# Will this change to a Trainium2 kernel pass its check?

The kernel runs 3 model parts in a row (ast, sdxl, stablelm) on the 8 cores of one Trainium2 chip. It is written with Tile and Bass and kept as a source tree under src/, which a build step joins into one file. The check builds it, runs it in the instruction-level simulator with the race detector on, and compares the outputs with a reference. The source before the change passes.

## The change

~~~diff
--- a/src/ast/attention.py
+++ b/src/ast/attention.py
@@ -1,11 +1,10 @@
 from src.ast import config as cfg
-from src.common import heads, products, qkv
+from src.common import heads, products, qkv, rows
 from src.common.banks import Banks
 from src.common.gathered import Gathered
 from src.common.heads import HIGH, LOW
 from src.common.products import Job
 from src.common.norm import normalize, turn
-from src.common.project import add_rows
 from src.common.section import Section
 from src.common.shapes import CORES, PART
 from src.common.units import Attention, Unit
@@ -23,8 +22,8 @@
         jobs = [Job(weight, columns[j], bank, lambda token, j=j: made.update({j: token})) for j, bank in enumerate((4, 6, 2))]
         products.run(s, banks, source.group, jobs, products.halves(cfg.COLS))
         env.stream.signal()
-        keys = [qkv.key(s, banks, 4, rows, slot, made[0], cols.col("b_k", i, rows)) for slot, rows in enumerate((LOW, HIGH))]
-        queries = [qkv.query(s, banks, 6, rows, unit, half, made[1], cols.col("b_q", i, rows)) for unit, rows, half in ((0, LOW, 0), (1, LOW, 1), (2, HIGH, None))]
+        keys = [qkv.key(s, banks, 4, part, slot, made[0], cols.col("b_k", i, part)) for slot, part in enumerate((LOW, HIGH))]
+        queries = [qkv.query(s, banks, 6, part, unit, half, made[1], cols.col("b_q", i, part)) for unit, part, half in ((0, LOW, 0), (1, LOW, 1), (2, HIGH, None))]
         banks.release(4, 2, *keys)
         banks.release(6, 2, *queries)
         units = [Unit(u, slot, outs[u], (queries[u],), (keys[slot],), ()) for u, slot in enumerate((0, 0, 1))]
@@ -45,7 +44,7 @@
     whole = env.tile(f"a{i}.mf")[:].rearrange("e r h t -> e r (h t)")
     middle = env.tile(f"a{i}.ms")[:].rearrange("e (j h) t -> e j (h t)", h=2)
     wof, wos = env.tile(f"a{i}.wof"), env.tile(f"a{i}.wos")
-    terms = [(whole[:, r, :], wof[:, r, :]) for r in range(CORES)]
-    terms += [(middle[:, j, :], wos[:, j, :]) for j in range(CORES // 2)]
-    add_rows(env, env.tile("a.x")[:], terms, env.tile("a.bo")[:, i, :])
+    early = [(whole[:, r, :], wof[:, r, :]) for r in range(CORES)]
+    late = [(middle[:, j, :], wos[:, j, :]) for j in range(CORES // 2)]
+    rows.project(env, f"a{i}_out", env.tile("a.x")[:], early, late, env.tile("a.bo")[:, i, :])
 
--- a/src/ast/plan.py
+++ b/src/ast/plan.py
@@ -8,13 +8,13 @@
 WAVES = (3, 3)
 def layer(i):
     a = f"a{i}"
-    early = ("setup", "a0.qkv")[i]
+    first, attn, mlp = (("setup", "a0.qkv", "a0.qkv"), ("a0.up", "a0.up", "a1.qkv"))[i]
     return [
-        Buffer(f"{a}.wqkv", [PART, cfg.COLS, 6 * HEAD], BF16, early, f"{a}.qkv"),
-        Buffer(f"{a}.wof", [HEAD, CORES, cfg.WIDTH], BF16, f"{a}.qkv", f"{a}.out"),
-        Buffer(f"{a}.wos", [HEAD, CORES // 2, cfg.WIDTH], BF16, f"{a}.qkv", f"{a}.out"),
-        Buffer(f"{a}.wup", [PART, cfg.COLS, cfg.HIDDEN * PART], BF16, f"{a}.qkv", f"{a}.up"),
-        Buffer(f"{a}.wdown", [PART, cfg.HIDDEN, cfg.WIDTH], BF16, f"{a}.qkv", f"{a}.up"),
+        Buffer(f"{a}.wqkv", [PART, cfg.COLS, 6 * HEAD], BF16, first, f"{a}.qkv"),
+        Buffer(f"{a}.wof", [HEAD, CORES, cfg.WIDTH], BF16, attn, f"{a}.out"),
+        Buffer(f"{a}.wos", [HEAD, CORES // 2, cfg.WIDTH], BF16, attn, f"{a}.out"),
+        Buffer(f"{a}.wup", [PART, cfg.COLS, cfg.HIDDEN * PART], BF16, mlp, f"{a}.up"),
+        Buffer(f"{a}.wdown", [PART, cfg.HIDDEN, cfg.WIDTH], BF16, mlp, f"{a}.up"),
         Buffer(f"{a}.n1", [SHARD, cfg.WIDTH], BF16, f"{a}.norm", f"{a}.norm"),
         *gathered.buffers(f"{a}.1", cfg.COLS, SHARD, f"{a}.norm", f"{a}.qkv"),
         *(Buffer(f"{a}.mu{u}", [HEAD, CORES, HALF], BF16, f"{a}.qkv", f"{a}.out") for u in range(2 * cfg.WHOLE + 1)),
@@ -33,8 +33,8 @@
         Buffer("a.bdown", [1, cfg.LAYERS, cfg.WIDTH], BF16, "setup", "a1.sum"),
         Buffer("a.xin", [SHARD, cfg.WIDTH], BF16, "setup", "setup"),
         Buffer("a.x", [SHARD, cfg.WIDTH], F32, "setup", "a1.sum"),
-        Buffer("y0", [SHARD, cfg.WIDTH], BF16, "a1.sum", "s.attn"),
-        Buffer("y0.all", [SHARD, CORES, cfg.WIDTH], BF16, "s.norm", "s.out"),
+        Buffer("y0", [SHARD, cfg.WIDTH], BF16, "a1.sum", "a.publish"),
+        Buffer("y0.all", [SHARD, CORES, cfg.WIDTH], BF16, "a.publish", "s.cross"),
         *(b for i in range(cfg.LAYERS) for b in layer(i)),
     ]
 
--- a/src/common/project.py
+++ b/src/common/project.py
@@ -1,15 +1,5 @@
-from src.common.matmul import Wide, accumulate
-from src.common.shapes import ALU, F32, PART, SHARD, even_pieces
+from src.common.matmul import Wide
+from src.common.shapes import SHARD
 def weights_first(env, weight, cols, depth, moving, pieces=2, size=4 * SHARD):
     return Wide(env, cols.stop - cols.start, pieces, size).fill(lambda k: weight[:, k, cols], moving, depth)
-def add_rows(env, x, terms, bias):
-    for start, size in even_pieces(x.shape[1], 1024):
-        cuts = even_pieces(size, 512)
-        out = Wide(env, SHARD, len(cuts), cuts[0][1])
-        for i, (at, n) in enumerate(cuts):
-            cols = slice(start + at, start + at + n)
-            pairs = [(lhs, rows[:, cols]) for lhs, rows in terms]
-            pairs.append((env.tile("ones")[:1, :SHARD], bias[:, cols]))
-            accumulate(env, out.piece(i), pairs)
-            env.nc.vector.tensor_tensor(out=x[:, cols], in0=x[:, cols], in1=out.piece(i), op=ALU.add)
 
--- /dev/null
+++ b/src/common/rows.py
@@ -0,0 +1,16 @@
+from src.common.banks import Banks
+from src.common.section import Section
+from src.common.shapes import ALU, SHARD, even_pieces
+def project(env, name, x, early, late, bias):
+    cuts = even_pieces(x.shape[1], 512)
+    with Section(env, name) as s:
+        banks = Banks(env)
+        outs = [banks.flat(i)[:SHARD, :size] for i, (_, size) in enumerate(cuts)]
+        first = [(env.tile("ones")[:1, :SHARD], bias), *early]
+        for out, (at, size) in zip(outs, cuts):
+            s.accumulate(out, [(lhs, rows[:, at : at + size]) for lhs, rows in first], stop=False, mark=False)
+        for out, (at, size) in zip(outs, cuts):
+            made = s.accumulate(out, [(lhs, rows[:, at : at + size]) for lhs, rows in late], start=False)
+            here = x[:, at : at + size]
+            s.do("dve", env.nc.vector.tensor_tensor, out=here, in0=here, in1=out, op=ALU.add, needs=(made,))
+
--- a/src/schedule.py
+++ b/src/schedule.py
@@ -1,7 +1,7 @@
 STAGES = (
     ["setup", "a0.norm", "a.vectors", "a0.qkv", "a0.attn", "s.vectors", "a0.out", "a0.mnorm", "a0.up", "a0.down", "a0.sum"]
     + ["a1.norm", "s.memory", "a1.qkv", "a1.attn", "l.vectors", "a1.out", "a1.mnorm", "a1.up", "a1.down", "l.tables", "a1.sum"]
-    + ["s.norm", "a.publish", "s.qkv", "s.attn", "s.out", "s.cross", "s.cout", "s.mnorm", "s.up", "s.down", "s.sum"]
+    + ["s.norm", "s.qkv", "s.attn", "s.out", "a.publish", "s.cross", "s.cout", "s.mnorm", "s.up", "s.down", "s.sum"]
     + ["l.norm", "s.publish", "l.qkv", "l.attn", "l.out", "l.end"]
 )
 FIRST, LAST = STAGES[0], STAGES[-1]
--- a/src/sdxl/attention.py
+++ b/src/sdxl/attention.py
@@ -1,10 +1,9 @@
-from src.common import heads, products, qkv
+from src.common import heads, products, qkv, rows
 from src.common.banks import Banks
 from src.common.gathered import Gathered
 from src.common.heads import HIGH, LOW
 from src.common.products import Job
 from src.common.norm import normalize, turn
-from src.common.project import add_rows
 from src.common.section import Section
 from src.common.shapes import CORES, HEAD, PART
 from src.common.units import Attention, Unit
@@ -25,9 +24,9 @@
             return Job(weight, slice(j * PART, j * PART + rows), bank, lambda token: made.update({j: token}))
         products.run(s, banks, source.group, [job(0, 4), job(1, 6), job(2, 2)], products.halves(cfg.COLS))
         env.stream.signal()
-        keys = [qkv.key(s, banks, bank, rows, slot, made[j]) for slot, (j, bank, rows) in enumerate(((0, 4, LOW), (0, 4, HIGH), (2, 2, LOW)))]
+        keys = [qkv.key(s, banks, bank, part, slot, made[j]) for slot, (j, bank, part) in enumerate(((0, 4, LOW), (0, 4, HIGH), (2, 2, LOW)))]
         places = ((1, 6, LOW, 0), (1, 6, LOW, 1), (1, 6, HIGH, 0), (1, 6, HIGH, 1), (2, 2, HIGH, None))
-        queries = [qkv.query(s, banks, bank, rows, unit, half, made[j]) for unit, (j, bank, rows, half) in enumerate(places)]
+        queries = [qkv.query(s, banks, bank, part, unit, half, made[j]) for unit, (j, bank, part, half) in enumerate(places)]
         banks.release(4, 2, keys[1])
         banks.release(6, 2, queries[3])
         banks.release(2, 2, keys[2], queries[4])
@@ -44,14 +43,14 @@
 def send(env):
     outs = [env.tile(f"s.mu{u}") for u in range(len(UNIT_SLOTS))]
     whole, middle = env.tile("s.mf"), env.tile("s.ms")
-    places = [(whole[rows, :, half, :], outs[2 * i + half][:]) for i, rows in enumerate((LOW, HIGH)) for half in (0, 1)]
+    places = [(whole[part, :, half, :], outs[2 * i + half][:]) for i, part in enumerate((LOW, HIGH)) for half in (0, 1)]
     env.exchange.swap([places, [(middle[:], outs[4][:])]])
 def out(env):
     heads.clear_maxima(env)
     whole = env.tile("s.mf")[:].rearrange("e r h t -> e r (h t)")
     middle = env.tile("s.ms")[:].rearrange("e (j h) t -> e j (h t)", h=2)
     wof, wos = env.tile("s.wof"), env.tile("s.wos")
-    terms = [(whole[:, r, :], wof[:, r, :]) for r in range(CORES)]
-    terms += [(middle[:, j, :], wos[:, j, :]) for j in range(CORES // 2)]
-    add_rows(env, env.tile("s.x")[:], terms, env.tile("s.bo")[:])
+    early = [(whole[:, r, :], wof[:, r, :]) for r in range(CORES)]
+    late = [(middle[:, j, :], wos[:, j, :]) for j in range(CORES // 2)]
+    rows.project(env, "s_out", env.tile("s.x")[:], early, late, env.tile("s.bo")[:])
 
--- a/src/sdxl/cross.py
+++ b/src/sdxl/cross.py
@@ -1,6 +1,6 @@
-from src.common.matmul import Wide, accumulate
+from src.common import rows
+from src.common.matmul import accumulate
 from src.common.norm import normalize, turn
-from src.common.project import add_rows
 from src.common.shapes import ALU, AXIS, BF16, F32, HEAD, PART, SHARD
 from src.common.heads import HIGH, LOW, SCALE
 from src.common.softmax import exponential, negated_max
@@ -56,14 +56,14 @@
     nc, weights, rinv, mixed = env.nc, env.tile("s.cp"), env.tile("s.crinv"), env.tile("s.cmix")
     for first in range(0, 2 * PAIRS, 2 * PER):
         out = env.arena.psum("wide", [PART, 2, 512], F32)
-        rows = out[:SHARD, :, : PER * (HEAD + 1)].rearrange("p i (j e) -> p i j e", e=HEAD + 1)
+        sums = out[:SHARD, :, : PER * (HEAD + 1)].rearrange("p i (j e) -> p i j e", e=HEAD + 1)
         for j in range(2 * PER):
             m, o = divmod(first + j, 2)
-            nc.tensor.matmul(rows[:, j // PER, j % PER, :], lhsT=weights[:, o, m, :], rhs=value(env, first + j), start=True, stop=True)
+            nc.tensor.matmul(sums[:, j // PER, j % PER, :], lhsT=weights[:, o, m, :], rhs=value(env, first + j), start=True, stop=True)
         inverse = rinv[:, first : first + 2 * PER].rearrange("p (i j) -> p i j", i=2)[:, :, :, None]
-        nc.vector.reciprocal(inverse, rows[:, :, :, HEAD:])
+        nc.vector.reciprocal(inverse, sums[:, :, :, HEAD:])
         dst = mixed[:, first : first + 2 * PER, :].rearrange("p (i j) e -> p i j e", i=2)
-        nc.vector.tensor_tensor(out=dst, in0=rows[:, :, :, :HEAD], in1=inverse.to_broadcast(dst.shape), op=ALU.mult)
+        nc.vector.tensor_tensor(out=dst, in0=sums[:, :, :, :HEAD], in1=inverse.to_broadcast(dst.shape), op=ALU.mult)
     flat, columns = mixed[:].rearrange("p n e -> p (n e)"), env.tile("s.cm")
     for first, copy in ((0, nc.vector.tensor_copy), (PER, nc.scalar.copy)):
         turned = env.arena.psum("one", [PART, PER, SHARD], BF16)
@@ -78,7 +78,8 @@
     weigh(env)
     mix(env)
 def out(env):
-    columns, weight = env.tile("s.cm"), env.tile("s.wco")
-    add_rows(env, env.tile("s.x")[:], [(columns[:, k, :], weight[:, k, :]) for k in range(cfg.COLS)], env.tile("s.bco")[:])
-assert Wide and cfg.MEM == PART
+    columns, weight, half = env.tile("s.cm"), env.tile("s.wco"), cfg.COLS // 2
+    terms = [(columns[:, k, :], weight[:, k, :]) for k in range(cfg.COLS)]
+    rows.project(env, "s_cross_out", env.tile("s.x")[:], terms[:half], terms[half:], env.tile("s.bco")[:])
+assert cfg.MEM == PART
 
--- a/src/sdxl/plan.py
+++ b/src/sdxl/plan.py
@@ -38,8 +38,8 @@
         *cross(),
         Buffer("s.x", [SHARD, cfg.WIDTH], F32, "s.norm", "s.sum"),
         Buffer("s.wqkv", [PART, cfg.COLS, 3 * cfg.MINE], BF16, "a1.qkv", "s.qkv"),
-        Buffer("s.wof", [PART, CORES, cfg.WIDTH], BF16, "a1.qkv", "s.out"),
-        Buffer("s.wos", [HEAD, CORES // 2, cfg.WIDTH], BF16, "a1.qkv", "s.out"),
+        Buffer("s.wof", [PART, CORES, cfg.WIDTH], BF16, "s.qkv", "s.out"),
+        Buffer("s.wos", [HEAD, CORES // 2, cfg.WIDTH], BF16, "s.qkv", "s.out"),
         Buffer("s.wgate", [PART, cfg.COLS, cfg.HIDDEN * PART], BF16, "s.attn", "s.up"),
         Buffer("s.wup", [PART, cfg.COLS, cfg.HIDDEN * PART], BF16, "s.attn", "s.up"),
         Buffer("s.wdown", [PART, cfg.HIDDEN, cfg.WIDTH], BF16, "s.attn", "s.up"),
~~~

## Review

The change rewrites the output projections around Section and Banks, moves a.publish after s.out and shifts buffer lifetimes. The new rows.project calls s.accumulate with stop, start and mark and s.do with needs. What do those methods in src/common/section.py do with dependencies, start and stop?

~~~text
$ cat -n src/common/section.py | sed -n '1,70p'
1	ENGINES = ("pe", "act", "dve", "pool")
2	class Token:
3	    def __init__(self, engine, value):
4	        self.engine, self.value = engine, value
5	class Semaphores:
6	    def __init__(self, env, sets=2):
7	        self.sets = [{e: env.tc.alloc_semaphore(f"section{i}_{e}") for e in ENGINES} for i in range(sets)]
8	        self.turn = 0
9	    def take(self):
10	        self.turn += 1
11	        return self.sets[self.turn % len(self.sets)]
12	class Section:
13	    def __init__(self, env, name):
14	        self.env, self.name, self.sems = env, name, env.semaphores.take()
15	        nc = env.nc
16	        self.queues = {"pe": nc.tensor, "act": nc.scalar, "dve": nc.vector, "pool": nc.gpsimd}
17	        self.count, self.seen, self.early = dict.fromkeys(ENGINES, 0), {}, {}
18	        self.used = {e: {} for e in ENGINES}
19	        self.unmarked = False
20	    def __enter__(self):
21	        self.done = {}
22	        self.body = self.env.tc.tile_critical(name=self.name, done=self.done)
23	        self.body.__enter__()
24	        return self
25	    def __exit__(self, *error):
26	        assert error[0] or not self.unmarked, f"{self.name}: the last matmul does not count"
27	        for engine in ENGINES:
28	            tiles = [t for name, t in self.used[engine].items() if name not in self.early]
29	            if self.count[engine]:
30	                self.done.setdefault((self.sems[engine], self.count[engine]), []).extend(t[:] for t in tiles)
31	        for tile, tokens in self.early.values():
32	            for token in tokens:
33	                self.done.setdefault((self.sems[token.engine], token.value), []).append(tile[:])
34	        return self.body.__exit__(*error)
35	    def finish(self, tile, *tokens):
36	        self.early[tile[:].tensor.name] = (tile, tokens)
37	    def finish_all(self, token, *tiles):
38	        for tile in tiles:
39	            self.finish(tile, token)
40	    def need(self, engine, *tokens):
41	        for token in tokens:
42	            if token is not None and self.seen.get((engine, token.engine), 0) < token.value:
43	                self.queues[engine].wait_ge(self.sems[token.engine], token.value)
44	                self.seen[engine, token.engine] = token.value
45	    def touch(self, engine, aps):
46	        for ap in aps:
47	            name = getattr(getattr(ap, "tensor", None), "name", None)
48	            if name in self.env.arena.by_tensor:
49	                self.used[engine][name] = self.env.arena.by_tensor[name]
50	    def mark(self, engine, instruction):
51	        instruction.then_inc(self.sems[engine], 1)
52	        self.count[engine] += 1
53	        return Token(engine, self.count[engine])
54	    def do(self, engine, call, *args, needs=(), **kwargs):
55	        if engine == "pool" and self.count[engine]:
56	            needs = (*needs, Token(engine, self.count[engine]))
57	        self.need(engine, *needs)
58	        self.touch(engine, (*args, *kwargs.values()))
59	        return self.mark(engine, call(*args, **kwargs))
60	    def matmul(self, out, lhs, rhs, start=True, stop=True, needs=(), mark=False):
61	        self.need("pe", *needs)
62	        self.touch("pe", (out, lhs, rhs))
63	        instruction = self.env.nc.tensor.matmul(out, lhsT=lhs, rhs=rhs, start=start, stop=stop)
64	        self.unmarked = not mark
65	        return self.mark("pe", instruction) if mark else None
66	    def accumulate(self, out, pairs, needs=(), start=True, stop=True, mark=True):
67	        last, token = len(pairs) - 1, None
68	        for i, (lhs, rhs) in enumerate(pairs):
69	            token = self.matmul(out, lhs, rhs, start and i == 0, stop and i == last, needs if i == 0 else (), mark and i == last)
70	        return token
~~~

rows.project builds a Banks object and takes banks.flat(i) for each cut. Which PSUM memory does Banks hold, what does flat return, and how does release work?

~~~text
$ cat -n src/common/banks.py | sed -n '1,19p'
1	from src.common.shapes import F32, PART
2	TILES = ((0, 2), (2, 2), (4, 2), (6, 2))
3	COLUMNS = 512
4	class Banks:
5	    def __init__(self, env):
6	        self.tiles = [(first, count, env.arena.banks(first, [PART, count, COLUMNS], F32)) for first, count in TILES]
7	        self.free = [()] * 8
8	    def view(self, bank, count=1):
9	        for first, n, tile in self.tiles:
10	            if first <= bank and bank + count <= first + n:
11	                return tile[:, bank - first : bank - first + count, :]
12	        raise AssertionError((bank, count))
13	    def flat(self, bank):
14	        return self.view(bank)[:, 0, :]
15	    def needs(self, bank, count=1):
16	        return [token for i in range(bank, bank + count) for token in self.free[i]]
17	    def release(self, bank, count, *tokens):
18	        for i in range(bank, bank + count):
19	            self.free[i] = tokens
~~~

banks.py showed four fixed tiles of two banks each, all taken from the arena when Banks is built. Buffer lifetimes in the plans are moved by the change. How does src/common/arena.py place buffers and PSUM tiles?

~~~text
$ cat -n src/common/arena.py | sed -n '1,52p'
1	from src.common.shapes import F32
2	ALIGN = 64
3	class Buffer:
4	    def __init__(self, name, shape, dtype, first, last):
5	        self.name, self.shape, self.dtype = name, shape, dtype
6	        self.first, self.last = first, last
7	        size = 4 if dtype == F32 else 2
8	        for n in shape[1:]:
9	            size *= n
10	        self.bytes = -(-size // ALIGN) * ALIGN
11	        self.offset = None
12	def place(buffers, stages):
13	    number = {s: i for i, s in enumerate(stages)}
14	    spans = {b.name: (number[b.first], number[b.last]) for b in buffers}
15	    done, top = [], 0
16	    for b in sorted(buffers, key=lambda b: (spans[b.name][0] - spans[b.name][1], -b.bytes)):
17	        lo, hi = spans[b.name]
18	        busy = sorted((o.offset, o.offset + o.bytes) for o in done if spans[o.name][0] <= hi and lo <= spans[o.name][1])
19	        at = 0
20	        for start, end in busy:
21	            if at + b.bytes <= start:
22	                break
23	            at = max(at, end)
24	        b.offset = at
25	        done.append(b)
26	        top = max(top, at + b.bytes)
27	    return top
28	class Arena:
29	    def __init__(self, tc, stack, buffers, stages, limit):
30	        used = place(buffers, stages)
31	        assert used <= limit, f"SBUF plan takes {used} of {limit} bytes per partition"
32	        self.used, self.buffers, self.live = used, {b.name: b for b in buffers}, {}
33	        assert len(self.buffers) == len(buffers)
34	        self.by_tensor, self.turn = {}, dict.fromkeys(GROUPS, 0)
35	        self.pool = stack.enter_context(tc.sbuf_pool(name="arena", bufs=1))
36	        self.psum_pool = stack.enter_context(tc.psum_pool(name="banks", bufs=1))
37	    def known(self, tile):
38	        self.by_tensor[tile[:].tensor.name] = tile
39	        return tile
40	    def tile(self, name):
41	        if name not in self.live:
42	            b = self.buffers[name]
43	            self.live[name] = self.known(self.pool.tile(b.shape, b.dtype, name=name.replace(".", "_"), offset=b.offset))
44	        return self.live[name]
45	    def banks(self, first, shape, dtype=F32):
46	        return self.known(self.psum_pool.tile(shape, dtype, name=f"bank{first}", offset=first * BANK_BYTES))
47	    def psum(self, group, shape, dtype=F32):
48	        firsts = GROUPS[group]
49	        self.turn[group] += 1
50	        return self.banks(firsts[self.turn[group] % len(firsts)], shape, dtype)
51	BANK_BYTES = 2048
52	GROUPS = {"wide": (0, 2), "one": (4, 5, 6, 7)}
~~~

arena.py showed that place packs buffers by first and last stage, with no use check in those lines. The change moves a.publish in the stage list. How does src/schedule.py order the stages against loads, and does it check buffer lifetimes?

~~~text
$ cat -n src/schedule.py | sed -n '1,20p'
1	STAGES = (
2	    ["setup", "a0.norm", "a.vectors", "a0.qkv", "a0.attn", "s.vectors", "a0.out", "a0.mnorm", "a0.up", "a0.down", "a0.sum"]
3	    + ["a1.norm", "s.memory", "a1.qkv", "a1.attn", "l.vectors", "a1.out", "a1.mnorm", "a1.up", "a1.down", "l.tables", "a1.sum"]
4	    + ["s.norm", "a.publish", "s.qkv", "s.attn", "s.out", "s.cross", "s.cout", "s.mnorm", "s.up", "s.down", "s.sum"]
5	    + ["l.norm", "s.publish", "l.qkv", "l.attn", "l.out", "l.end"]
6	)
7	FIRST, LAST = STAGES[0], STAGES[-1]
8	def run(env, layers):
9	    work, loads = {}, {}
10	    for layer_loads, layer_stages in layers:
11	        work.update(layer_stages(env))
12	        for name, make in layer_loads(env):
13	            loads.setdefault(env.arena.buffers[name].first, []).append((name, make))
14	    assert set(work) == set(STAGES) - {"setup"} | ({"setup"} & set(work)), set(work) ^ set(STAGES)
15	    for stage in STAGES:
16	        before = env.stream.signals
17	        with env.nc.named_scope(stage):
18	            work[stage]()
19	            for name, make in loads.get(stage, ()):
20	                env.stream.load(name.replace(".", "_"), make(), env.stream.signals if env.stream.signals > before else 0)
~~~

schedule.py showed that loads are issued after the work of a stage, at the first stage of the buffer. A Section alternates two semaphore sets, so new sections shift which one is reused. Nothing printed so far says how Tile treats overlapping offsets and done lists. Which pages and lines in docs/ speak of critical blocks, done and offset?

~~~text
$ grep -rnE 'critical|done=|offset=' docs
(library or docs, not printed)
~~~

The grep showed lines on critical sections in docs/trainium-docs/programming-models/02-tile.md, from line 118 on. What do those lines say of counts, done and reuse?

~~~text
$ cat -n docs/trainium-docs/programming-models/02-tile.md | sed -n '114,176p'
(library or docs, not printed)
~~~

Of a semaphore listed in done, the reference lines said that its values count from the entry of the section, that Tile adds its entry count to the body's own wait_ge, and that increments are held back until the section before has made all of its own; that bears on the shared sets. Which lines of src/ open a Section, signal the stream, take banks, or use a gather, swap or the sync queue?

~~~text
$ grep -rnE 'Section\(env|stream\.signal|Banks\(env|\.swap\(|\.gather\(|nc\.sync|queue\.|psum\(|sem_|wait_|no_sync|barrier|tile_critical' src
src/sdxl/cross.py:24:        out = env.arena.psum("one", [PART, 512], F32)
src/sdxl/cross.py:37:        scores = env.arena.psum("wide", [PART, 2 * per, cfg.MEM], F32)
src/sdxl/cross.py:42:        row = env.arena.psum("wide", [PART, 2, 512], F32)
src/sdxl/cross.py:50:        scores = env.arena.psum("wide", [PART, 2, 512], F32)
src/sdxl/cross.py:58:        out = env.arena.psum("wide", [PART, 2, 512], F32)
src/sdxl/cross.py:69:        turned = env.arena.psum("one", [PART, PER, SHARD], BF16)
src/sdxl/layer.py:33:    env.exchange.gather([(every[:], env.tile("y1")[:])])
src/sdxl/layer.py:34:    env.nc.sync.dma_start(out=env.outs[1].rearrange("(r p) c -> p r c", r=CORES), in_=every[:])
src/sdxl/mlp.py:19:    with Section(env, "s_mlp") as s:
src/sdxl/mlp.py:20:        banks = Banks(env)
src/sdxl/memory.py:9:        turned = env.arena.psum("one", [PART, 8, PART], BF16)
src/sdxl/memory.py:20:    out = env.arena.psum("one", [PART, 512], F32)
src/sdxl/memory.py:26:    env.exchange.gather([(keys[:].rearrange(flat[1]), k[:].rearrange(flat[0])), (vals[:].rearrange(flat[1]), v[:].rearrange(flat[0]))])
src/sdxl/attention.py:21:    with Section(env, "s_attention") as s:
src/sdxl/attention.py:22:        banks = Banks(env)
src/sdxl/attention.py:27:        env.stream.signal()
src/sdxl/attention.py:48:    env.exchange.swap([places, [(middle[:], outs[4][:])]])
src/sdxl/weights.py:35:            env.nc.sync.dma_start(out=env.tile(f"s.{name}")[:], in_=env.ins[f"sdxl_b_{name[1:]}"][None, :])
src/schedule.py:16:        before = env.stream.signals
src/schedule.py:20:                env.stream.load(name.replace(".", "_"), make(), env.stream.signals if env.stream.signals > before else 0)
src/common/norm.py:20:        turned = [env.arena.psum("one", [PART, 8, PART], BF16) for _ in (0, 1)]
src/common/section.py:22:        self.body = self.env.tc.tile_critical(name=self.name, done=self.done)
src/common/section.py:43:                self.queues[engine].wait_ge(self.sems[token.engine], token.value)
src/common/arena.py:47:    def psum(self, group, shape, dtype=F32):
src/common/shares.py:19:        self.env.exchange.swap([[(dst[:].rearrange(flat), src[:].rearrange(flat))] for dst, src in zip(self.shares, self.parts)])
src/common/stream.py:8:        self.env.nc.tensor.sem_inc(self.go, 1)
src/common/stream.py:11:        queue, arrived = self.env.nc.sync, self.ring[self.turn % RING]
src/common/stream.py:14:        with self.env.tc.tile_critical(name="load_" + name, done={(arrived, 16 * len(loads)): [t[:] for t in tiles.values()]}):
src/common/stream.py:16:                queue.wait_ge(self.go, behind)
src/common/stream.py:18:                queue.dma_start(out=view, in_=source).then_inc(arrived, 16)
src/common/mlp.py:31:            s.env.stream.signal()
src/common/mlp.py:54:        out = env.arena.psum("one", [PART, 512], F32)
src/common/consts.py:18:    nc.sync.dma_start(out=raw[:], in_=table[:, :])
src/common/columns.py:15:            self.env.nc.sync.dma_start(out=self.env.tile(f"{self.tag}.rows")[self.used : self.used + rows, start : start + view.shape[1]], in_=view)
src/common/columns.py:20:        turned = env.arena.psum("one", [PART, self.count], BF16)
src/common/gathered.py:23:        self.env.exchange.gather([(dst[:].rearrange(flat[0]), src[:].rearrange(flat[1])) for dst, src in zip(self.every, self.sent)])
src/common/matmul.py:10:        self.tile = env.arena.psum("wide", [PART, 2, 512], F32)
src/common/exchange.py:14:                group.wait_inc(arrived, count, acquire=[dst for dst, _ in wave])
src/common/softmax.py:10:    row, at = env.arena.psum("one", [PART, 512], F32), 0
src/common/softmax.py:20:    sums = env.arena.psum("one", [PART, 512], F32)
(66 lines in all)
~~~

The grep showed lines 8, 11 and 16 of stream.py: a sem_inc by PE on self.go, and a wait_ge on self.go by the sync queue for the number behind, which schedule.py line 20 sets to 0 for a stage without a signal. The stage move puts a.publish between s.out and s.cross; sdxl/layer.py line 33 showed a call to exchange.gather. How does src/common/exchange.py issue a gather, and with which semaphores or ordering?

~~~text
$ cat -n src/common/exchange.py | sed -n '1,18p'
1	from src.common.shapes import CORES
2	EVERYONE = [list(range(CORES))]
3	class Exchange:
4	    def __init__(self, env):
5	        self.env = env
6	    def send(self, waves, kind, pattern):
7	        tc = self.env.tc
8	        targets = [dst for wave in waves for dst, _ in wave]
9	        with tc.collective(replica_groups=EVERYONE, shared_outs=targets, sems=len(waves)) as group:
10	            for arrived, wave in zip(group.sems, waves):
11	                count = 0
12	                for dst, src in wave:
13	                    count += group.remote_dma_broadcast_einops(dst, src, remote_sem=arrived, **{kind: pattern})
14	                group.wait_inc(arrived, count, acquire=[dst for dst, _ in wave])
15	    def gather(self, pairs):
16	        self.send([[pair] for pair in pairs], "repeat", "R p f -> S p R f")
17	    def swap(self, waves):
18	        self.send(waves, "rearrange", "R p S f -> S p R f")
~~~

exchange.py showed each gather as one tc.collective with shared_outs and one wait_inc per pair. The Buffer shapes are given in names such as cfg.COLS, WIDTH, HIDDEN and MINE. What are the values of the constants assigned at the left margin in src/, apart from imports?

~~~text
$ grep -rnE '^(PART|CORES|SHARD|HEAD|HALF|WIDTH|COLS|HIDDEN|MEM|MINE|MEM_COLS|WHOLE|LAYERS|PAIRS|PER|PIECE|DIM|KV|[A-Z_]+, [A-Z_, ]+|[A-Z_]+) = ' src
src/main.py:19:SBUF_BYTES = 212_800
src/main.py:20:LAYERS = ((ast_layer.loads, ast_layer.stages), (sdxl_layer.loads, sdxl_layer.stages), (stablelm_layer.loads, stablelm_layer.stages))
src/sdxl/cross.py:9:PAIRS = cfg.WIDTH // PART
src/sdxl/cross.py:10:PER = 5
src/sdxl/config.py:2:WIDTH = 1280
src/sdxl/config.py:3:COLS = WIDTH // PART
src/sdxl/config.py:4:MEM = 128
src/sdxl/config.py:5:MEM_COLS = 2048 // PART
src/sdxl/config.py:6:WHOLE = 2
src/sdxl/config.py:7:MINE = (WHOLE + 1) * HEAD
src/sdxl/config.py:8:HIDDEN = 5120 // CORES // PART
src/sdxl/config.py:9:EPS = "eps5"
src/sdxl/config.py:10:PAIR, ALL = ("core_a", "core_b"), ("core_a", "core_b", "hbm")
src/sdxl/config.py:11:SHARDING = {
src/sdxl/plan.py:6:COLUMNS = 6 * cfg.COLS + 2 * cfg.HIDDEN
src/sdxl/plan.py:7:WAVES = (5, 5)
src/sdxl/plan.py:8:SLOTS = cfg.WHOLE + 1
src/sdxl/attention.py:12:UNIT_SLOTS = (0, 0, 1, 1, 2)
src/sdxl/weights.py:6:BY_BLOCK = "(k p) c -> p k c"
src/schedule.py:1:STAGES = (
src/schedule.py:7:FIRST, LAST = STAGES[0], STAGES[-1]
src/common/products.py:4:PIECE = GROUP * SHARD
src/common/norm.py:2:STATS = 24
src/common/section.py:1:ENGINES = ("pe", "act", "dve", "pool")
src/common/units.py:4:BUFS = 2
src/common/units.py:5:BLOCKS, CUTS = TOKENS // PART, UNIT // PART
src/common/arena.py:2:ALIGN = 64
src/common/arena.py:51:BANK_BYTES = 2048
src/common/arena.py:52:GROUPS = {"wide": (0, 2), "one": (4, 5, 6, 7)}
src/common/banks.py:2:TILES = ((0, 2), (2, 2), (4, 2), (6, 2))
src/common/banks.py:3:COLUMNS = 512
src/common/stream.py:1:RING = 8
src/common/mlp.py:6:PAIRS = (0, 2, 4, 6)
src/common/mlp.py:49:SOFTMAX_TABLE = "natural_log_exp_and_others"
src/common/consts.py:4:EPS = {"eps5": 1e-5, "eps6": 1e-6}
src/common/consts.py:5:NEVER = -1e30
src/common/gathered.py:3:GROUP = 4
src/common/exchange.py:2:EVERYONE = [list(range(CORES))]
src/common/shapes.py:2:CORES = 8
src/common/shapes.py:3:PART = 128
(91 lines in all)
~~~

sdxl/config.py gave WIDTH 1280. How does src/common/shapes.py cut 1280 into pieces of at most 512, and does it need an exact division?

~~~text
$ cat -n src/common/shapes.py | sed -n '1,18p'
1	from concourse import mybir
2	CORES = 8
3	PART = 128
4	TOKENS = 768
5	SHARD = TOKENS // CORES
6	HEAD = 64
7	BF16 = mybir.dt.bfloat16
8	F32 = mybir.dt.float32
9	ALU = mybir.AluOpType
10	ACT = mybir.ActivationFunctionType
11	AXIS = mybir.AxisListType
12	def blocks(total, size):
13	    return [(at, min(size, total - at)) for at in range(0, total, size)]
14	def even_pieces(total, most):
15	    count = -(-total // most)
16	    while total % count:
17	        count += 1
18	    return blocks(total, total // count)
~~~

The 02-tile.md grep pointed to line 48 on overlapping offsets. What do lines 44 to 100 of that page say of a tile written over older bytes?

~~~text
$ cat -n docs/trainium-docs/programming-models/02-tile.md | sed -n '44,100p'
(library or docs, not printed)
~~~

The callers of add_rows and of names in common.project were not shown in full. Which lines of src/ import from common.project or touch y0?

~~~text
$ grep -rnE 'add_rows|common\.project|\"y0|y0\.all|clear_maxima|common import .*project|import project' src
src/sdxl/cross.py:3:from src.common.project import add_rows
src/sdxl/cross.py:82:    add_rows(env, env.tile("s.x")[:], [(columns[:, k, :], weight[:, k, :]) for k in range(cfg.COLS)], env.tile("s.bco")[:])
src/sdxl/layer.py:15:        "s.norm": lambda: (enter(env, env.tile("y0")), attention.norm(env, cols)),
src/sdxl/memory.py:3:from src.common.project import weights_first
src/sdxl/attention.py:7:from src.common.project import add_rows
src/sdxl/attention.py:50:    heads.clear_maxima(env)
src/sdxl/attention.py:56:    add_rows(env, env.tile("s.x")[:], terms, env.tile("s.bo")[:])
src/common/project.py:5:def add_rows(env, x, terms, bias):
src/common/heads.py:22:def clear_maxima(env):
src/ast/layer.py:16:    work["a1.sum"] = lambda: (last(), env.nc.vector.tensor_copy(env.tile("y0")[:], env.tile("a.x")[:]))
src/ast/layer.py:24:    every = env.tile("y0.all")
src/ast/layer.py:25:    env.exchange.gather([(every[:], env.tile("y0")[:])])
src/ast/plan.py:36:        Buffer("y0", [SHARD, cfg.WIDTH], BF16, "a1.sum", "s.attn"),
src/ast/plan.py:37:        Buffer("y0.all", [SHARD, CORES, cfg.WIDTH], BF16, "s.norm", "s.out"),
src/ast/attention.py:8:from src.common.project import add_rows
src/ast/attention.py:44:    heads.clear_maxima(env)
src/ast/attention.py:50:    add_rows(env, env.tile("a.x")[:], terms, env.tile("a.bo")[:, i, :])
~~~

shapes.py lines 14 to 18 cut 1280 into four pieces of 320, and the add_rows callers are in three of the files that the change edits. Two points stay open: bank tiles never written, and load sections scheduled ahead of earlier DMAs.

## Verdict

1. The change puts three output projections into Sections, starts weights at other stages and moves a.publish after s.out.
2. PSUM: shapes.py 14-18 cuts 1280 into four pieces of 320; banks.py 13-14 gives each piece its own bank. section.py 66-70 marks the last late matmul, and DVE waits for it. Before, Tile ordered this; now the token does, and section.py 27-30 lists the touched tiles in done.
3. Counts: for semaphores listed in done, as section.py 29-30 lists them, 02-tile.md 157 adds the entry count to the body's own waits and holds increments back for the section before, so the two alternating sets should stay ordered.
4. Bytes: y0 now ends at a.publish, its last reader (ast/layer.py 25). y0.all may share bytes with s.wof, which ends at s.out; by 02-tile.md 48 the first write of a tile placed with offset= waits for the last use of tiles written before on its bytes; 87, on pool reuse, wants a tile that other cores write listed with the signal that allows the writes, for which shared_outs is one way.
5. Names: add_rows has no caller outside three of the files that the change edits.
6. Weightiest risk: loads at a0.up wait for stream_go and could block earlier sync DMAs. By arena.py 16-25, a1.wqkv and a1.wof likely lie on bytes of a0 tiles used until a0.out, so they come later. Open: exact placement, s.wof's load order, and unwritten bank tiles. Likely passes.

Forecast: passes.

## The check

~~~text
tile_stack_ast_sdxl_stablelm.py: 45 modules, 1653 lines
Relative error of output 0 in the simulator: 3.861e-03
Relative error of output 1 in the simulator: 4.696e-03
Relative error of output 2 in the simulator: 4.705e-03
1 passed
~~~

## What the pass rests on

The check printed 1 passed with three relative errors below 0.005, so the changed kernel passes. The strongest guard seems the made token in rows.project, which makes DVE wait for the late matmuls. Where do the libraries raise RaceCondition or the uninitialized message?

~~~text
$ grep -rnE 'RaceCondition|potentially conflicting|uninitialized' lib/concourse
(library or docs, not printed)
~~~

The changed source now holds rows.py in src/common. What are the exact lines with the made token and its use in s.do?

~~~text
$ cat -n src/common/rows.py | sed -n '1,16p'
1	from src.common.banks import Banks
2	from src.common.section import Section
3	from src.common.shapes import ALU, SHARD, even_pieces
4	def project(env, name, x, early, late, bias):
5	    cuts = even_pieces(x.shape[1], 512)
6	    with Section(env, name) as s:
7	        banks = Banks(env)
8	        outs = [banks.flat(i)[:SHARD, :size] for i, (_, size) in enumerate(cuts)]
9	        first = [(env.tile("ones")[:1, :SHARD], bias), *early]
10	        for out, (at, size) in zip(outs, cuts):
11	            s.accumulate(out, [(lhs, rows[:, at : at + size]) for lhs, rows in first], stop=False, mark=False)
12	        for out, (at, size) in zip(outs, cuts):
13	            made = s.accumulate(out, [(lhs, rows[:, at : at + size]) for lhs, rows in late], start=False)
14	            here = x[:, at : at + size]
15	            s.do("dve", env.nc.vector.tensor_tensor, out=here, in0=here, in1=out, op=ALU.add, needs=(made,))
~~~

rows.py line 15 passes made to s.do, so DVE waits for the late matmuls of its bank; the lib/ grep pointed to race_detector.pyi lines 41 to 54 for the race classes, and did not show which message comes first. With that wait gone, does the run stop at the DVE read of PSUM, and under which name?

In src/common/rows.py line 15, needs=(made,) makes DVE wait for the PE count set by the last late matmul into the same bank. 02-tile.md says that Tile adds no waits between instructions of a critical body, so this token is the guard in the body between the PE writes and the DVE add. Without it DVE should read a bank before PE has written it, or while PE is still accumulating.

~~~diff
--- a/src/common/rows.py
+++ b/src/common/rows.py
@@ -12,5 +12,5 @@
         for out, (at, size) in zip(outs, cuts):
             made = s.accumulate(out, [(lhs, rows[:, at : at + size]) for lhs, rows in late], start=False)
             here = x[:, at : at + size]
-            s.do("dve", env.nc.vector.tensor_tensor, out=here, in0=here, in1=out, op=ALU.add, needs=(made,))
+            s.do("dve", env.nc.vector.tensor_tensor, out=here, in0=here, in1=out, op=ALU.add)
 
~~~

The build should pass; the run should stop in a0_out at the DVE add of rows.py line 15, likely as a bad read of a bank that PE has not yet written, or else as a RaceCondition between PE and DVE.

~~~text
tile_stack_ast_sdxl_stablelm.py: 45 modules, 1653 lines
E   concourse.bass_interp.WorkerRaceCondition: Worker process crashed during simulation: 1 (exit code 1), 2 (exit code 1), 3 (exit code 1), 4 (exit code 1), 5 (exit code 1), 6 (exit code 1), 7 (exit code 1), 8 (exit code 1)
E   Worker 1 raised bass_rust.PsumBankConflict: PSUM bank conflict (core 0): DVE READ(bank0_499) and the earlier PE WRITE(bank0_499) both use PSUM bank 0, partitions 0-31, and nothing orders them: the earlier instruction is PE instruction #124 and engine DVE is only synchronized with PE instructions through #123. Two engines may not access one 2048-byte PSUM bank within the same 32-partition quadrant at the same time, reads included and whether or not their bytes overlap (here partitions 0-95 on PE and 0-95 on DVE): the bank is one single-ported RAM per partition and the hardware does not arbitrate. On trn2 the NEFF runs to completion and NRT reports TRAINIUM_NC_ERROR_TYPE_PSUM_COLLISION (NRT_EXEC_COMPLETED_WITH_ERR, code 1004), a colliding read can return corrupted data and a colliding Activation or DVE write is mostly dropped; measured for every pairing of a PE write, an Activation read or write and a DVE read or write in one block, clean across quadrants and across banks. Order the two with a semaphore wait, or put them on different banks. (neuron-cc's scheduler fences such pairs,
E   Prior Instruction I-503 :  PE Matmult out=[dt.float32@bank0_499_set:[[1024, 96], [1, 384]]] in=[dt.bfloat16@a_bo_194_set:[[1536, 1], [1, 384]], dt.bfloat16@ones_124_set:[[128, 1], [1, 96]]] start_tensor_calc=True stop_tensor_calc=False tile_size=(32, 128) tile_position=(0, 0)  layer=timed_kernel/a0.out
E   Current Instruction I-525 : DVE TensorTensor out=[dt.float32@a_x_118_set:[[768, 96], [1, 384]]] in=[dt.float32@a_x_118_set:[[768, 96], [1, 384]], dt.float32@bank0_499_set:[[1024, 96], [1, 384]]] op=AluOpType.add  update:S[section0_dve]++1 layer=timed_kernel/a0.out
E   Prior WRITE AP: PhysicalAccessPattern(ap=[[1024, 96], [1, 384]], offset=0, dtype=dt.float32, dynamic_ap_info=None, memref='bank0_499', memsetref='bank0_499_set', shape_register=None, bass_ap=None)
E   Current READ AP: PhysicalAccessPattern(ap=[[1024, 96], [1, 384]], offset=0, dtype=dt.float32, dynamic_ap_info=None, memref='bank0_499', memsetref='bank0_499_set', shape_register=None, bass_ap=None)
E   Prior Instruction Traceback:
E     File "test_sim_stack_ast_sdxl_stablelm.py", line 1161, in test_tile_stack_ast_sdxl_stablelm
E       _rtest()
E     File "test_sim_stack_ast_sdxl_stablelm.py", line 867, in test_tile_stack_ast_sdxl_stablelm
E       _ret = tile_stack_ast_sdxl_stablelm_kernel(tc, ins, outs)
E     File "src/main.py:40, in tile_stack_ast_sdxl_stablelm_kernel
E       schedule__run(env, LAYERS)
E     File "src/schedule.py:18, in schedule__run
E       work[stage]()
E     File "src/ast/layer.py:14, in <lambda>
E       work[f"a{i}.{name}"] = lambda i=i, stage=stage: stage(env, i)
E     File "src/ast/attention.py:49, in ast_attention__out
E       common_rows__project(env, f"a{i}_out", env.tile("a.x")[:], early, late, env.tile("a.bo")[:, i, :])
E     File "src/common/rows.py:11, in common_rows__project
E       s.accumulate(out, [(lhs, rows[:, at : at + size]) for lhs, rows in first], stop=False, mark=False)
E     File "src/common/section.py:69, in accumulate
E       token = self.matmul(out, lhs, rhs, start and i == 0, stop and i == last, needs if i == 0 else (), mark and i == last)
E     File "src/common/section.py:63, in matmul
E       instruction = self.env.nc.tensor.matmul(out, lhsT=lhs, rhs=rhs, start=start, stop=stop)
E   Current Instruction Traceback:
E     File "test_sim_stack_ast_sdxl_stablelm.py", line 1161, in test_tile_stack_ast_sdxl_stablelm
E       _rtest()
E     File "test_sim_stack_ast_sdxl_stablelm.py", line 867, in test_tile_stack_ast_sdxl_stablelm
E       _ret = tile_stack_ast_sdxl_stablelm_kernel(tc, ins, outs)
E     File "src/main.py:40, in tile_stack_ast_sdxl_stablelm_kernel
E       schedule__run(env, LAYERS)
E     File "src/schedule.py:18, in schedule__run
E       work[stage]()
E     File "src/ast/layer.py:14, in <lambda>
E       work[f"a{i}.{name}"] = lambda i=i, stage=stage: stage(env, i)
E     File "src/ast/attention.py:49, in ast_attention__out
E       common_rows__project(env, f"a{i}_out", env.tile("a.x")[:], early, late, env.tile("a.bo")[:, i, :])
E     File "src/common/rows.py:15, in common_rows__project
E       s.do("dve", env.nc.vector.tensor_tensor, out=here, in0=here, in1=out, op=common_shapes__ALU.add)
E     File "src/common/section.py:59, in do
E       return self.mark(engine, call(*args, **kwargs))
E   (The other workers' errors are in this exception's `raised`, and on stderr.)
1 failed
~~~

## Why

In src/common/rows.py, line 15 passes made, the token of the last late matmul into a bank, to s.do. Section.need turns it into a wait_ge by DVE on the section's PE semaphore before DVE adds the bank into x. Without it, the run failed in a0.out with PsumBankConflict on bank0_499, between the DVE add and the earlier bias matmul of line 11; of the outcomes the try named, the race came, not the bad read it rated likelier. This bears out the wait; the runs do not isolate the moved a.publish, the new buffer lifetimes or the load order. In these runs the add failed with nothing ordering it after PE's write and held with made; before the change, add_rows passed outside any Section, with no wait written in its source.

Read before the verdict: src/common/section.py:1-70, src/common/banks.py:1-19, src/common/arena.py:1-52, src/schedule.py:1-20, docs/trainium-docs/programming-models/02-tile.md:114-176, src/common/exchange.py:1-18, src/common/shapes.py:1-18, docs/trainium-docs/programming-models/02-tile.md:44-100.
